# Will this change to a Trainium2 kernel pass its check?

The kernel runs 3 model parts in a row (opt, t5dec, granited) on the 8 cores of one Trainium2 chip. It is written with Tile and Bass and kept as a source tree under src/, which a build step joins into one file. The check builds it, runs it in the instruction-level simulator with the race detector on, and compares the outputs with a reference. The source before the change passes.

## The change

~~~diff
--- a/src/common/arena.py
+++ b/src/common/arena.py
@@ -1,6 +1,6 @@
 from src.common.mesh import F32, P, mybir
 KB = 1024
-ZONES = {"weights": 133 * KB, "work": 73 * KB}
+ZONES = {"weights": 125 * KB, "work": 81 * KB}
 SPARE = 14 * KB
 BANKS = {"acc": (0, 1, 5), "score": (2, 3), "turn": (4,), "mix": (6,), "stat": (7,)}
 BANK = 2 * KB
--- a/src/common/down.py
+++ b/src/common/down.py
@@ -1,5 +1,5 @@
-from src.common.matmul import cost
-from src.common.mesh import BF16, HALF, P
+from src.common.matmul import MM, MM32
+from src.common.mesh import BF16, P
 from src.common.groups import copy_to, pairs_of
 from src.common.tasks import need, work
 LOADS = 4
@@ -11,16 +11,11 @@
         names = [f"{name}{d}" for d in range(first, first + per_section)]
         yield need(*names)
         loads = [cx.stream.get(n) for n in names]
-        groups = []
-        for d, load in enumerate(loads):
-            blocks = load.shape[1] if t <= P else 1
-            for b in range(0, load.shape[1], blocks):
-                at = 4 * (first + d) + HALF * b
-                groups.append((pairs_of(cx, load[:, b : b + blocks], lambda k: hid[:, k, :], tiles), copy_to(part[:, at : at + HALF * blocks, :])))
-        cx.pipeline.run("down", groups, [P, HALF * blocks, t], [hid, *loads], [part])
+        groups = [(pairs_of(cx, load, lambda k: hid[:, k, :], tiles), copy_to(part[:, 4 * (first + d) : 4 * (first + d) + 4, :])) for d, load in enumerate(loads)]
+        cx.pipeline.run("down", groups, [P, 4, t], [hid, *loads], [part])
         for n in names:
             cx.stream.done(n)
-        yield work(4 * per_section * tiles * cost(t))
+        yield work(4 * per_section * tiles * (MM if t > 64 else MM32))
     cx.arena.give(hid)
     return part
 
--- a/src/common/exchange.py
+++ b/src/common/exchange.py
@@ -2,12 +2,13 @@
 from src.common.tasks import Step
 READY, FLIGHT, LOADED, GATED = 2.0, 3.5, 3.0, 1.5
 RATE = 16.0
-LANES = {"chunk0": 128, "chunk1": 256}
+LANES = ("chunk0", "chunk1", "chunk2")
+WIDTH = 2048
 OUTS = ("y0", "y1")
 class Lane:
-    def __init__(self, arena, name, tokens):
-        self.buffers = [arena.take(f"{name}buffer", [P, 2 * CORES * tokens], BF16) for _ in range(2)]
-        self.rows = arena.take(f"{name}rows", [CORES, 4 * tokens], BF16)
+    def __init__(self, arena, name):
+        self.buffers = [arena.take(f"{name}buffer", [P, WIDTH], BF16) for _ in range(2)]
+        self.rows = arena.take(f"{name}rows", [CORES, 512], BF16)
         self.big = self.count = 0
         self.slots = ()
     def next(self, small):
@@ -21,7 +22,7 @@
     def __init__(self, cx, stack):
         tc, arena = cx.tc, cx.arena
         self.cx, self.busy, self.eta = cx, 0.0, 0.0
-        self.lanes = {name: Lane(arena, name, tokens) for name, tokens in LANES.items()}
+        self.lanes = {name: Lane(arena, name) for name in LANES}
         self.outs = {name: tc.nc.dram_tensor(f"rows_{name}", [P, CORES, 256], BF16)[:, :, :] for name in OUTS}
         tiles = [t for lane in self.lanes.values() for t in (*lane.buffers, lane.rows)] + list(self.outs.values())
         sems = 2 * len(self.lanes) + len(self.outs)
--- a/src/common/matmul.py
+++ b/src/common/matmul.py
@@ -1,8 +1,6 @@
 from src.common.mesh import HALF
 MM = 0.067
 MM32 = 0.030
-def cost(columns):
-    return max(MM32, MM * columns / 128)
 def gathered(recv, t):
     return lambda k: recv[:, k // HALF, (k % HALF) * t : (k % HALF + 1) * t]
 
--- a/src/common/output.py
+++ b/src/common/output.py
@@ -1,23 +1,19 @@
 from src.common.exchange import OUTS
 from src.common.mesh import BF16, HALF, OWN, P
 from src.common.tasks import after, need
-def store_rows(cx, y, out, lane, patience=20.0, event=None):
+def store_rows(cx, y, out_rows, lane, patience=20.0, event=None):
     nc, arena = cx.nc, cx.arena
     if event:
         yield need(event)
-    t, blocks = min(P, y.shape[2]), -(-y.shape[2] // P)
-    mine = arena.take("mine", [t, blocks, OWN], BF16)
-    for b in range(blocks):
-        turned = arena.bank("turn", [t, HALF, P], BF16)
-        for j in range(HALF):
-            nc.tensor.transpose(turned[:, j, :], y[:, j, b * P : b * P + t], cx.consts.ident)
-        nc.vector.tensor_copy(mine[:, b, :], turned.rearrange("t j p -> t (j p)"))
-    flat = mine.rearrange("t b f -> t (b f)")
-    rows = cx.exchange.gather_out(lane, flat) if lane in OUTS else cx.exchange.gather(lane, flat)
+    t = y.shape[2]
+    turned = arena.bank("turn", [t, HALF, P], BF16)
+    for j in range(HALF):
+        nc.tensor.transpose(turned[:, j, :], y[:, j, :], cx.consts.ident)
+    mine = arena.take("mine", [t, OWN], BF16)
+    nc.vector.tensor_copy(mine, turned.rearrange("t j p -> t (j p)"))
+    rows = cx.exchange.gather_out(lane, mine) if lane in OUTS else cx.exchange.gather(lane, mine)
     arena.give(mine, y)
     yield cx.exchange.arrival()
     yield after(patience)
-    for b in range(blocks):
-        block = out[b * P : b * P + t, :].rearrange("t (r f) -> t r f", f=OWN)
-        nc.gpsimd.dma_start(out=block, in_=rows[:, :, b * OWN : (b + 1) * OWN])
+    nc.gpsimd.dma_start(out=out_rows, in_=rows.rearrange("t r f -> t (r f)"))
 
--- a/src/common/tasks.py
+++ b/src/common/tasks.py
@@ -23,8 +23,6 @@
         self.stream, self.tasks, self.events, self.clock = stream, [], set(), 0.0
     def add(self, name, steps, rank):
         self.tasks.append(Task(name, steps, rank, self.clock))
-    def rank(self, name, rank):
-        next(t for t in self.tasks if t.name == name).rank = rank
     def mark(self, event):
         self.events.add(event)
     def when(self, task):
--- a/src/opt/config.py
+++ b/src/opt/config.py
@@ -1,10 +1,11 @@
 from src.common.mesh import CORES, P, SPLIT
 LAYERS = 2
 TOKENS = 384
-CHUNKS = ((0, 128), (128, 256))
+CHUNKS = TOKENS // P
 UP = 8192 // CORES
 UP_TILES = UP // P
 EPS = 1e-5
+OUT_WINDOWS = (None, None, None)
 SHARDS = {
     "opt_w_down": (None, SPLIT, None),
     **{f"opt_{n}": (None, SPLIT) for n in ("b_q", "b_k", "b_v", "b_o", "g_m", "b_m", "b_up", "b_down")},
--- a/src/opt/entry.py
+++ b/src/opt/entry.py
@@ -3,55 +3,48 @@
 from src.common.mesh import ACT, ALU, BF16, D, F32, HALF, KT, OWN, P
 from src.common.stream import Load
 from src.common.tasks import after, need, work
-from src.opt.config import CHUNKS, EPS, TOKENS
+from src.opt.config import CHUNKS, EPS
 STATS = 512
-def blocks(c):
-    first, t = CHUNKS[c]
-    return [((first + at) // P, at) for at in range(0, t, P)]
 def loads(ins):
-    return [Load(f"opt_x{b}", ins["opt_x"][b * P : (b + 1) * P, :].rearrange("p (k f) -> p k f", f=P), (KT, P)) for b in range(TOKENS // P)]
+    return [Load(f"opt_x{c}", ins["opt_x"][c * P : (c + 1) * P, :].rearrange("p (k f) -> p k f", f=P), (KT, P)) for c in range(CHUNKS)]
 class Prompt:
     def __init__(self, cx):
-        self.cx, self.own, self.left = cx, None, len(CHUNKS)
+        self.cx, self.own, self.left = cx, None, CHUNKS
     def load_own(self):
-        self.own = self.cx.arena.take("xown", [P, TOKENS // P, OWN], BF16)
+        self.own = self.cx.arena.take("xown", [P, CHUNKS, OWN], BF16)
         mine = self.cx.ins["opt_x"][:, bass.ds(self.cx.rank * OWN, OWN)]
         self.cx.nc.gpsimd.dma_start(out=self.own, in_=mine.rearrange("(c p) f -> p c f", p=P))
     def slice(self, c):
         cx = self.cx
-        x = cx.arena.take("x", [P, HALF, CHUNKS[c][1]], F32)
-        for b, at in blocks(c):
-            turned = cx.arena.bank("turn", [P, HALF, P], BF16)
-            for j in range(HALF):
-                cx.nc.tensor.transpose(turned[:, j, :], self.own[:, b, j * P : (j + 1) * P], cx.consts.ident)
-            cx.nc.vector.tensor_copy(x[:, :, at : at + P], turned)
+        turned = cx.arena.bank("turn", [P, HALF, P], BF16)
+        for j in range(HALF):
+            cx.nc.tensor.transpose(turned[:, j, :], self.own[:, c, j * P : (j + 1) * P], cx.consts.ident)
+        x = cx.arena.take("x", [P, HALF, P], F32)
+        cx.nc.vector.tensor_copy(x, turned)
         self.left -= 1
         if not self.left:
             cx.arena.give(self.own)
         return x
     def norm(self, c):
-        h = self.cx.arena.take("h", [P, KT, CHUNKS[c][1]], BF16)
-        for b, at in blocks(c):
-            yield from self.norm_block(b, h[:, :, at : at + P])
-        return h
-    def norm_block(self, b, h):
         cx = self.cx
         nc, arena = cx.nc, cx.arena
-        yield need(f"opt_x{b}")
-        rows = cx.stream.get(f"opt_x{b}").rearrange("p k f -> p (k f)")
+        yield need(f"opt_x{c}")
+        rows = cx.stream.get(f"opt_x{c}").rearrange("p k f -> p (k f)")
         moments, scale = arena.take("moments", [P, 2]), arena.take("scale", [P, 1])
         flat = arena.take("flat", [P, KT, P], BF16)
+        out = flat.rearrange("p k f -> p (k f)")
         stats = arena.take("stats", [P, D // STATS, 6])
         for n in range(D // STATS):
             nc.vector.bn_stats(stats[:, n, :], rows[:, n * STATS : (n + 1) * STATS])
         nc.vector.bn_aggr(moments, stats.rearrange("p n s -> p (n s)"))
         inverse_root(cx, scale, moments[:, 1:2], EPS)
         yield after(3.2)
-        nc.vector.tensor_scalar(flat.rearrange("p k f -> p (k f)"), rows, moments[:, 0:1], scale, ALU.subtract, ALU.mult)
-        cx.stream.done(f"opt_x{b}")
+        nc.vector.tensor_scalar(out, rows, moments[:, 0:1], scale, ALU.subtract, ALU.mult)
+        cx.stream.done(f"opt_x{c}")
         arena.give(stats, moments, scale)
         yield after(1.0)
         yield need("first vectors")
+        h = arena.take("h", [P, KT, P], BF16)
         for half in range(2):
             tp = arena.bank(("turn", "score")[half], [P, 8, P], BF16)
             for k in range(8):
@@ -66,4 +59,5 @@
             yield work(0.6)
         arena.give(flat)
         yield after(2.0)
+        return h
 
--- a/src/opt/ffn.py
+++ b/src/opt/ffn.py
@@ -1,6 +1,6 @@
 from src.common.down import down_parts
 from src.common.layernorm import layer_norm
-from src.common.matmul import cost, gathered
+from src.common.matmul import MM, gathered
 from src.common.mesh import ACT, ALU, BF16, HALF, KT, P
 from src.common.groups import tiles_of
 from src.common.residual import add_rows, reduce_parts
@@ -17,23 +17,22 @@
         return last
     return empty
 def hidden(cx, i, recv):
-    t = recv.shape[2] // HALF
-    hid, bias = cx.arena.take("hid", [P, UP_TILES, t], BF16), cx.vec.col("opt_b_up", 0)
+    hid, bias = cx.arena.take("hid", [P, UP_TILES, P], BF16), cx.vec.col("opt_b_up", 0)
     for first in range(0, UP_TILES // HALF, 2):
         names = [f"opt{i}up{u}" for u in (first, first + 1)]
         yield need(*names)
         loads = [cx.stream.get(n) for n in names]
-        groups = [(tiles_of(cx, loads[u], 0, gathered(recv, t), KT), relu_out(cx, hid, i, first + u)) for u in range(2)]
-        cx.pipeline.run("up", groups, [P, HALF, t], [recv, *loads], [hid, bias])
+        groups = [(tiles_of(cx, loads[u], 0, gathered(recv, P), KT), relu_out(cx, hid, i, first + u)) for u in range(2)]
+        cx.pipeline.run("up", groups, [P, HALF, P], [recv, *loads], [hid, bias])
         for n in names:
             cx.stream.done(n)
-        yield work(64 * cost(t))
+        yield work(64 * MM)
     return hid
 def feed_forward(cx, i, x, lane):
     vec = cx.vec
     recv = yield from layer_norm(cx, x, lambda j: vec.col("opt_g_m", j, i), lambda j: vec.col("opt_b_m", j, i), EPS, lane)
     hid = yield from hidden(cx, i, recv)
-    part = yield from down_parts(cx, f"opt{i}down", hid, UP_TILES, x.shape[2])
+    part = yield from down_parts(cx, f"opt{i}down", hid, UP_TILES, P)
     acc = yield from reduce_parts(cx, part, lane)
     add_rows(cx, x, acc, lambda j: vec.col("opt_b_down", j, i))
     yield work(0.6)
--- a/src/opt/layer.py
+++ b/src/opt/layer.py
@@ -1,26 +1,26 @@
 from src.common.arena import SPARE
 from src.common.mesh import BF16, HALF, OWN, P
 from src.common.output import store_rows
-from src.opt.config import CHUNKS, LAYERS, TOKENS
+from src.opt.config import CHUNKS, LAYERS, OUT_WINDOWS, TOKENS
 from src.opt.ffn import feed_forward
 from src.opt.selfattn import self_attention
 def stores(cx):
-    return [(cx.arena.take("keys", [P, HALF, TOKENS], BF16), cx.arena.take("vals", [P, TOKENS // P, OWN], BF16)) for _ in range(LAYERS)]
+    return [(cx.arena.take("keys", [P, HALF, TOKENS], BF16), cx.arena.take("vals", [P, CHUNKS, OWN], BF16)) for _ in range(LAYERS)]
 def chunk(cx, c, prompt, layers):
     lane = f"chunk{c}"
     x = None
     for i in range(LAYERS):
         x = yield from self_attention(cx, i, c, x, layers[i], lane, prompt)
         yield from feed_forward(cx, i, x, lane)
+    y = cx.arena.take("y", x.shape, BF16)
+    cx.nc.vector.tensor_copy(y, x)
+    cx.arena.give(x)
+    if c == 0:
+        first = cx.arena.take("first", y.shape, BF16)
+        cx.nc.vector.tensor_copy(first, y)
     cx.tasks.mark(f"opt chunk{c}")
-    if all(f"opt chunk{b}" in cx.tasks.events for b in range(len(CHUNKS))):
+    if all(f"opt chunk{b}" in cx.tasks.events for b in range(CHUNKS)):
         cx.arena.spare = SPARE
-    first = cx.arena.take("first", x.shape, BF16) if c == 0 else None
-    if first is not None:
-        cx.nc.vector.tensor_copy(first, x)
-    y, (begin, t) = cx.arena.take("y", x.shape, BF16), CHUNKS[c]
-    cx.nc.vector.tensor_copy(y, x)
-    cx.tasks.add(f"out{c}", store_rows(cx, y, cx.outs[0][begin : begin + t, :], lane if c else "y0"), 20 + c)
-    cx.arena.give(x)
-    return first
+    cx.tasks.add(f"out{c}", store_rows(cx, y, cx.outs[0][c * P : (c + 1) * P, :], lane if c else "y0", event=OUT_WINDOWS[c]), 20 + c)
+    return None if c else first
 
--- a/src/opt/plan.py
+++ b/src/opt/plan.py
@@ -4,10 +4,9 @@
 from src.opt.config import CHUNKS, LAYERS, UP
 def loads(ins, i):
     out = []
-    uses = len(CHUNKS)
     for n in ("q", "k", "v", "o", "up"):
-        out += column_blocks(f"opt{i}{n}", ins[f"opt_w_{n}"][i], uses)
-    return out + column_pairs(f"opt{i}down", ins["opt_w_down"][i], uses)
+        out += column_blocks(f"opt{i}{n}", ins[f"opt_w_{n}"][i], CHUNKS)
+    return out + column_pairs(f"opt{i}down", ins["opt_w_down"][i], CHUNKS)
 def first_vectors(ins):
     return [(f"opt_{n}_first", 8, ins[f"opt_{n}_a"][0:1, :].rearrange("i (r f) -> (i r) f", f=OWN)) for n in "gb"]
 def late_vectors(cx):
--- a/src/opt/qkv.py
+++ b/src/opt/qkv.py
@@ -1,15 +1,13 @@
 from src.common.groups import copy_to, rows_of, tiles_of
-from src.common.matmul import cost
+from src.common.matmul import MM
 from src.common.mesh import ACT, ALU, BF16, HALF, KT, OWN, P, over
 from src.common.pipeline import ACT as ONLY_ACT
 from src.common.pipeline import DVE
 from src.common.tasks import need, work
-from src.opt.config import CHUNKS
-from src.opt.entry import blocks
 def bias_out(cx, out, pair, col):
     def empty(bank, engine):
         if engine is cx.nc.vector:
-            return engine.tensor_tensor(out, bank, over(pair, out.shape[2]), ALU.add)
+            return engine.tensor_tensor(out, bank, over(pair, P), ALU.add)
         for j in range(HALF):
             last = engine.activation(out[:, j, :], bank[:, j, :], ACT.Identity, bias=col(j))
         return last
@@ -17,23 +15,21 @@
 def project_heads(cx, i, c, recv, h, store):
     vec, w = cx.vec, cx.stream
     keys, vals = store
-    first, t = CHUNKS[c]
     yield need("vectors")
-    q = cx.arena.take("q", [P, HALF, t], BF16)
-    for out, n, engines in ((q, "q", DVE), (keys[:, :, first : first + t], "k", ONLY_ACT)):
+    q = cx.arena.take("q", [P, HALF, P], BF16)
+    for out, n, engines in ((q, "q", DVE), (keys[:, :, c * P : (c + 1) * P], "k", ONLY_ACT), (vals[:, c, :], "v", DVE)):
         load = f"opt{i}{n}0"
         yield need(load)
-        bias = vec.pair(f"opt_b_{n}", i)
-        empty = bias_out(cx, out, bias, lambda j, n=n: vec.col(f"opt_b_{n}", j, i))
-        cx.pipeline.run(n, [(tiles_of(cx, w.get(load), 0, h, KT), empty)], [P, HALF, t], [recv, w.get(load)], [out, bias], engines)
+        if n == "v":
+            group, shape, outputs = (rows_of(cx, w.get(load), h, KT), copy_to(out)), [P, OWN], [out]
+        else:
+            bias = vec.pair(f"opt_b_{n}", i)
+            empty = bias_out(cx, out, bias, lambda j, n=n: vec.col(f"opt_b_{n}", j, i))
+            group, shape, outputs = (tiles_of(cx, w.get(load), 0, h, KT), empty), [P, HALF, P], [out, bias]
+        cx.pipeline.run(n, [group], shape, [recv, w.get(load)], outputs, engines)
         w.done(load)
-        yield work(32 * cost(t))
-    load = f"opt{i}v0"
-    yield need(load)
-    groups = [(rows_of(cx, w.get(load), lambda k, at=at: h(k)[:, at : at + P], KT), copy_to(vals[:, b, :])) for b, at in blocks(c)]
-    cx.pipeline.run("v", groups, [P, OWN], [recv, w.get(load)], [vals], DVE)
-    w.done(load)
-    cx.tasks.mark(f"opt{i}keys{c}")
-    yield work(32 * cost(t))
+        if n == "v":
+            cx.tasks.mark(f"opt{i}keys{c}")
+        yield work(32 * MM)
     return q
 
--- a/src/opt/selfattn.py
+++ b/src/opt/selfattn.py
@@ -1,43 +1,41 @@
 from src.common.attention import attend
 from src.common.groups import add_to, tiles_of
 from src.common.layernorm import layer_norm
-from src.common.matmul import cost, gathered
+from src.common.matmul import MM, gathered
 from src.common.mesh import ALU, BF16, HALF, KT, P, over
 from src.common.pipeline import DVE
 from src.common.tasks import need, work
-from src.opt.config import CHUNKS, EPS
-from src.opt.entry import blocks
+from src.opt.config import EPS
 from src.opt.qkv import project_heads
 def self_attention(cx, i, c, x, store, lane, prompt):
-    arena, vec, t = cx.arena, cx.vec, CHUNKS[c][1]
+    nc, arena, vec = cx.nc, cx.arena, cx.vec
     if i == 0:
         recv = yield from prompt.norm(c)
         h = lambda k: recv[:, k, :]
     else:
         yield need("late vectors")
         recv = yield from layer_norm(cx, x, lambda j: vec.col("opt_g_a", j, i - 1), lambda j: vec.col("opt_b_a", j, i - 1), EPS, lane)
-        h = gathered(recv, t)
+        h = gathered(recv, P)
     q = yield from project_heads(cx, i, c, recv, h, store)
     if i == 0:
         arena.give(recv)
     yield need(*(f"opt{i}keys{b}" for b in range(c + 1)))
     keys, vals = store
-    send = arena.take("send", [P, HALF, t], BF16)
-    for b, at in blocks(c):
-        mix = yield from attend(cx, q[:, :, at : at + P], keys, lambda n: vals[:, n, :], b + 1, True)
-        cx.nc.vector.tensor_tensor(send[:, :, at : at + P], mix, over(vec.pair("opt_b_v", i), P), ALU.add)
-        yield work(0.07 * 4 * (b + 1))
+    mix = yield from attend(cx, q, keys, lambda b: vals[:, b, :], c + 1, True)
+    send = arena.take("send", [P, HALF, P], BF16)
+    nc.vector.tensor_tensor(send, mix, over(vec.pair("opt_b_v", i), P), ALU.add)
     got = cx.exchange.gather(lane, send.rearrange("p j t -> p (j t)"))
     arena.give(q, send)
     arrival = cx.exchange.arrival()
     if i == 0:
         x = prompt.slice(c)
+    yield work(0.07 * 4 * (c + 1))
     yield arrival
     yield need(f"opt{i}o0")
     load = cx.stream.get(f"opt{i}o0")
     bias = lambda j: vec.col("opt_b_o", j, i)
-    cx.pipeline.run("o", [(tiles_of(cx, load, 0, gathered(got, t), KT), add_to(cx, x, bias))], [P, HALF, t], [got, load], [x, bias(0)], DVE)
+    cx.pipeline.run("o", [(tiles_of(cx, load, 0, gathered(got, P), KT), add_to(cx, x, bias))], [P, HALF, P], [got, load], [x, bias(0)], DVE)
     cx.stream.done(f"opt{i}o0")
-    yield work(32 * cost(t))
+    yield work(32 * MM)
     return x
 
--- a/src/schedule.py
+++ b/src/schedule.py
@@ -36,7 +36,6 @@
     return first, rest, late
 def first_chunk(cx, prompt, stores, memory, caches):
     y0 = yield from opt_layer.chunk(cx, 0, prompt, stores)
-    cx.tasks.rank("chunk0", len(CHUNKS))
     y1 = yield from t5dec_layer.layer(cx, y0, memory, "chunk0")
     yield from granited_layer.layers(cx, y1, caches, "chunk0")
 def run(tc, ins, outs, stack):
@@ -56,7 +55,7 @@
             cx.tasks.add(group.name, group.turn(us), -1)
         stores, memory, caches = opt_layer.stores(cx), Memory(cx), Caches()
         cx.tasks.add("chunk0", first_chunk(cx, prompt, stores, memory, caches), 0)
-        for c in range(1, len(CHUNKS)):
+        for c in range(1, CHUNKS):
             cx.tasks.add(f"chunk{c}", opt_layer.chunk(cx, c, prompt, stores), c)
         cx.tasks.add("memory", memory.steps(cx), 5)
         cx.tasks.add("caches", caches.steps(cx), 10)
~~~

## Review

The diff turns LANES into three names of fixed WIDTH and changes the Lane constructor in src/common/exchange.py, so buffer sizes, row buffers and semaphore counts all move there. This read asks how Lane.next picks a buffer, what orders reuse of a lane's buffers, and how many semaphores the lanes and outputs now need.

~~~text
$ cat -n src/common/exchange.py | sed -n '1,80p'
1	from src.common.mesh import BF16, CORES, F32, GROUP, P
2	from src.common.tasks import Step
3	READY, FLIGHT, LOADED, GATED = 2.0, 3.5, 3.0, 1.5
4	RATE = 16.0
5	LANES = {"chunk0": 128, "chunk1": 256}
6	OUTS = ("y0", "y1")
7	class Lane:
8	    def __init__(self, arena, name, tokens):
9	        self.buffers = [arena.take(f"{name}buffer", [P, 2 * CORES * tokens], BF16) for _ in range(2)]
10	        self.rows = arena.take(f"{name}rows", [CORES, 4 * tokens], BF16)
11	        self.big = self.count = 0
12	        self.slots = ()
13	    def next(self, small):
14	        slot = self.slots[self.count % 2]
15	        self.count += 1
16	        if small:
17	            return self.rows, slot
18	        self.big += 1
19	        return self.buffers[self.big % 2], slot
20	class Exchange:
21	    def __init__(self, cx, stack):
22	        tc, arena = cx.tc, cx.arena
23	        self.cx, self.busy, self.eta = cx, 0.0, 0.0
24	        self.lanes = {name: Lane(arena, name, tokens) for name, tokens in LANES.items()}
25	        self.outs = {name: tc.nc.dram_tensor(f"rows_{name}", [P, CORES, 256], BF16)[:, :, :] for name in OUTS}
26	        tiles = [t for lane in self.lanes.values() for t in (*lane.buffers, lane.rows)] + list(self.outs.values())
27	        sems = 2 * len(self.lanes) + len(self.outs)
28	        self.cc = stack.enter_context(tc.collective(replica_groups=GROUP, shared_outs=tiles, sems=sems))
29	        for i, lane in enumerate(self.lanes.values()):
30	            lane.slots = self.cc.sems[2 * i : 2 * i + 2]
31	        self.out_slots = dict(zip(self.outs, self.cc.sems[2 * len(self.lanes) :]))
32	    def send(self, out, mine, slot, **pattern):
33	        inc = self.cc.remote_dma_broadcast_einops(out, mine, remote_sem=slot, **pattern)
34	        self.cc.wait_inc(slot, inc, acquire=[out])
35	        self.expect(out)
36	        return out
37	    def arrival(self):
38	        return Step(delay=self.eta - self.cx.tasks.clock)
39	    def gather(self, lane, mine):
40	        buffer, slot = self.lanes[lane].next(False)
41	        p, f = mine.shape
42	        out = buffer[0:p, 0 : CORES * f].rearrange("p (r f) -> p r f", r=CORES)
43	        return self.send(out, mine, slot, repeat="R p f -> S p R f")
44	    def gather_rows(self, lane, mine):
45	        buffer, slot = self.lanes[lane].next(True)
46	        return self.send(buffer[:, 0 : mine.shape[1]], mine, slot, repeat="R p f -> S (R p) f")
47	    def gather_both(self, lane, mine, row):
48	        buffer, slot = self.lanes[lane].next(False)
49	        p, f = mine.shape
50	        out, rows = buffer[0:p, 0 : CORES * f].rearrange("p (r f) -> p r f", r=CORES), self.lanes[lane].rows[:, 0 : 2 * row.shape[1]].bitcast(F32)
51	        inc = self.cc.remote_dma_broadcast_einops(out, mine, remote_sem=slot, repeat="R p f -> S p R f")
52	        inc += self.cc.remote_dma_broadcast_einops(rows, row, remote_sem=slot, repeat="R p f -> S (R p) f")
53	        self.cc.wait_inc(slot, inc, acquire=[out, rows])
54	        self.expect(out)
55	        return out, rows
56	    def expect(self, out):
57	        clock, stream = self.cx.tasks.clock, self.cx.stream
58	        self.busy = max(self.busy, clock + READY) + out.shape[0] * out.free_nbytes() / CORES / 1024 / RATE
59	        beside = FLIGHT + (LOADED if stream.busy > clock + READY else 0.0)
60	        self.eta = self.busy + (beside if stream.behind is None else GATED)
61	    def scatter(self, lane, parts):
62	        buffer, slot = self.lanes[lane].next(False)
63	        p, _, f = parts.shape
64	        out = buffer[0:p, 0 : CORES * f].rearrange("p (r f) -> p r f", r=CORES)
65	        return self.send(out, parts, slot, rearrange="R p S f -> S p R f")
66	    def gather_out(self, name, mine):
67	        return self.send(self.outs[name][0 : mine.shape[0]], mine, self.out_slots[name], repeat="R p f -> S p R f")
~~~

Lane.next alternates two buffers and two slots per lane, nothing in these lines orders a peer's read before the next write, and semaphores go from two lanes to three. The diff also moves the zone border in src/common/arena.py to 125 and 81 KB; this read asks how tiles are placed and given back.

~~~text
$ cat -n src/common/arena.py | sed -n '1,80p'
1	from src.common.mesh import F32, P, mybir
2	KB = 1024
3	ZONES = {"weights": 133 * KB, "work": 73 * KB}
4	SPARE = 14 * KB
5	BANKS = {"acc": (0, 1, 5), "score": (2, 3), "turn": (4,), "mix": (6,), "stat": (7,)}
6	BANK = 2 * KB
7	GRAIN = 32
8	def nbytes(shape, dtype):
9	    n = mybir.dt.size(dtype)
10	    for s in shape[1:]:
11	        n *= s
12	    return n
13	class Zone:
14	    def __init__(self, start, size):
15	        self.free, self.clock, self.low = [(start, start + size, 0)], 0, size
16	    def left(self):
17	        return sum(b - a for a, b, _ in self.free)
18	    def take(self, size, oldest):
19	        fits = [r for r in self.free if r[1] - r[0] >= size]
20	        if not fits:
21	            return None
22	        run = min(fits, key=lambda r: (r[2], r[0]) if oldest else r[0])
23	        self.free.remove(run)
24	        if run[1] - run[0] > size:
25	            self.free.append((run[0] + size, run[1], run[2]))
26	        self.low = min(self.low, self.left())
27	        return run[0]
28	    def give(self, start, size):
29	        self.clock += 1
30	        self.free.append((start, start + size, self.clock))
31	        self.free.sort()
32	        merged = [self.free[0]]
33	        for a, b, t in self.free[1:]:
34	            if merged[-1][1] == a:
35	                merged[-1] = (merged[-1][0], b, max(t, merged[-1][2]))
36	            else:
37	                merged.append((a, b, t))
38	        self.free = merged
39	class Arena:
40	    def __init__(self, tc, stack):
41	        self.sbuf = stack.enter_context(tc.sbuf_pool(name="arena", bufs=1))
42	        self.psum = stack.enter_context(tc.psum_pool(name="banks", bufs=1))
43	        self.zones, at = {}, 0
44	        for name, size in ZONES.items():
45	            self.zones[name] = Zone(at, size)
46	            at += size
47	        self.held, self.turn, self.count = {}, {}, 0
48	        self.spare = None
49	    def take(self, name, shape, dtype=F32, zone="work"):
50	        size = -(-nbytes(shape, dtype) // GRAIN) * GRAIN
51	        at = self.zones[zone].take(size, zone == "work")
52	        if at is None and self.spare is not None and self.zones["work"].left() >= size + self.spare:
53	            zone, at = "work", self.zones["work"].take(size, True)
54	        if at is None:
55	            assert zone == "weights", f"no room for {name}: {self.zones[zone].free}"
56	            return None
57	        self.count += 1
58	        tile = self.sbuf.tile(list(shape), dtype, name=f"{name}_{self.count}", offset=at)
59	        self.held[tile.tensor.name] = (zone, at, size)
60	        return tile
61	    def give(self, *tiles):
62	        for tile in tiles:
63	            zone, at, size = self.held.pop(tile.tensor.name)
64	            self.zones[zone].give(at, size)
65	    def bank(self, kind, shape, dtype=F32):
66	        n = self.turn[kind] = self.turn.get(kind, -1) + 1
67	        banks = BANKS[kind]
68	        assert nbytes(shape, dtype) <= BANK, (kind, shape)
69	        return self.psum.tile(list(shape), dtype, name=f"{kind}{n}", offset=banks[n % len(banks)] * BANK)
70	    def two_banks(self, kind):
71	        n = self.turn[kind] = len(BANKS[kind]) * (self.turn.get(kind, 0) // len(BANKS[kind]) + 1) + 1
72	        return self.psum.tile([P, 2, 512], F32, name=f"{kind}pair{n}", offset=BANKS[kind][0] * BANK)
~~~

Tiles get explicit offsets, a full work zone raises an assertion, and weights may spill into work once spare is set. From the diff, column_blocks and column_pairs now get three uses, and Arena.take can return None for weights. This read of src/common/stream.py asks when a load is issued, who releases it, and whether a smaller weights zone can stall it.

~~~text
$ cat -n src/common/stream.py | sed -n '1,80p'
1	from collections import deque
2	from dataclasses import dataclass
3	from src.common.mesh import BF16, P
4	RATE = 2150.0
5	RING = 8
6	GATED = True
7	LATE = 7.0
8	FORCED = 20
9	FIRST = 3.5
10	@dataclass
11	class Load:
12	    name: str
13	    source: object
14	    shape: tuple
15	    uses: int = 1
16	    tile: object = None
17	    there: float = 0.0
18	    @property
19	    def size(self):
20	        n = 2
21	        for s in self.shape:
22	            n *= s
23	        return n
24	class Stream:
25	    def __init__(self, tc, arena, loads):
26	        self.tc, self.nc, self.arena = tc, tc.nc, arena
27	        self.waiting, self.by_name, self.busy = deque(loads), {}, FIRST
28	        self.names, self.started = {x.name for x in loads}, 0
29	        self.behind, self.budget = None, float("inf")
30	        self.ring = [tc.alloc_semaphore(f"load{i}") for i in range(RING)]
31	    def gate(self, arrived, kb):
32	        if not GATED:
33	            return
34	        self.behind = self.arena.take("gate", [P, 1])
35	        self.nc.vector.tensor_copy(self.behind, arrived)
36	        self.budget = kb * 1024
37	    def force(self, clock):
38	        before = self.started
39	        self.budget = FORCED * 1024
40	        self.fill(clock)
41	        return self.started > before
42	    def close(self):
43	        if self.behind is not None:
44	            self.budget = 0
45	    def fill(self, clock):
46	        while self.waiting and self.budget > 0:
47	            load = self.waiting[0]
48	            if callable(load.source):
49	                load.source()
50	                self.waiting.popleft()
51	                continue
52	            load.tile = self.arena.take("w_" + load.name, [P, *load.shape], BF16, "weights")
53	            if load.tile is None:
54	                return
55	            self.waiting.popleft()
56	            self.by_name[load.name] = load
57	            if load.source is None:
58	                load.there = clock
59	                continue
60	            sem = self.ring[self.started % RING]
61	            self.started += 1
62	            self.budget -= load.size
63	            used = [load.tile] + [self.behind] * (self.behind is not None)
64	            parts = [(load.tile[:, n], x) for n, x in enumerate(load.source)] if isinstance(load.source, list) else [(load.tile, load.source)]
65	            with self.tc.tile_critical(name="w_" + load.name, done={(sem, 16 * len(parts)): used}):
66	                if self.behind is not None:
67	                    self.nc.sync.keepalive_nop([self.nc.sync.lower_ap(self.behind)])
68	                for tile, source in parts:
69	                    self.nc.sync.dma_start(out=tile, in_=source).then_inc(sem, 16)
70	            self.busy = max(self.busy, clock + (2.0 if self.behind is None else LATE)) + load.size / RATE
71	            load.there = self.busy
72	    def expected(self, name):
73	        assert name in self.names, name
74	        return self.by_name[name].there if name in self.by_name else None
75	    def get(self, name):
76	        return self.by_name[name].tile
77	    def done(self, name):
78	        load = self.by_name[name]
79	        load.uses -= 1
80	        if load.uses == 0:
~~~

A load's tile is taken in program order and its semaphore comes from an eight-entry ring under a critical section; an opt weight load with three uses reaches zero after three done calls, which three chunks supply if each calls it once. The diff changes group counts handed to cx.pipeline.run; this read asks which PSUM banks and engines a run takes, and in which order it reads and empties them.

~~~text
$ cat -n src/common/pipeline.py | sed -n '1,60p'
1	BOTH = ("vector", "scalar")
2	DVE, ACT = ("vector",), ("scalar",)
3	BANKS = 3
4	class Pipeline:
5	    def __init__(self, cx):
6	        self.cx = cx
7	        self.made = cx.tc.alloc_semaphore("made")
8	        self.emptied = {n: cx.tc.alloc_semaphore(f"emptied_{n}") for n in BOTH}
9	    def run(self, name, groups, shape, inputs, outputs, engines=BOTH):
10	        cx = self.cx
11	        nc = cx.nc
12	        banks = [cx.arena.bank("acc", shape) for _ in range(min(BANKS, len(groups)))]
13	        done = {(self.made, len(groups)): [t.tensor.ap() for t in inputs]}
14	        turn = [(self.emptied[engines[g % len(engines)]], g // len(engines) + 1) for g in range(len(groups))]
15	        for key in turn[-len(engines) :]:
16	            done[key] = [t.tensor.ap() for t in outputs]
17	        for n, bank in enumerate(banks):
18	            g = len(groups) - 1 - (len(groups) - 1 - n) % BANKS
19	            done.setdefault(turn[g], []).append(bank.tensor.ap())
20	        with cx.tc.tile_critical(name=name, done=done):
21	            for g, (multiply, empty) in enumerate(groups):
22	                bank, engine = banks[g % BANKS], getattr(nc, engines[g % len(engines)])
23	                if g >= BANKS:
24	                    nc.tensor.wait_ge(*turn[g - BANKS])
25	                multiply(bank).then_inc(self.made, 1)
26	                engine.wait_ge(self.made, g + 1)
27	                empty(bank, engine).then_inc(turn[g][0], 1)
~~~

Banks rotate through three acc banks under a critical section with made and emptied counts, and the single-group runs of the diff satisfy these lines. Lane reuse from exchange.py remains open: a lane with two users could break alternation. This grep asks which code uses each lane, the rows buffer, CHUNKS, LANES, store_rows and the removed helpers.

~~~text
$ grep -rnE 'chunk[012]|exchange\.(gather|scatter)|CHUNKS|store_rows\(|tasks\.rank|cost\(|blocks\(c|LANES|spare|\.close\(|\.gate\(' src
src/schedule.py:16:from src.opt.config import CHUNKS
src/schedule.py:39:    cx.tasks.rank("chunk0", len(CHUNKS))
src/schedule.py:40:    y1 = yield from t5dec_layer.layer(cx, y0, memory, "chunk0")
src/schedule.py:41:    yield from granited_layer.layers(cx, y1, caches, "chunk0")
src/schedule.py:58:        cx.tasks.add("chunk0", first_chunk(cx, prompt, stores, memory, caches), 0)
src/schedule.py:59:        for c in range(1, len(CHUNKS)):
src/common/down.py:23:        yield work(4 * per_section * tiles * cost(t))
src/common/output.py:4:def store_rows(cx, y, out, lane, patience=20.0, event=None):
src/common/output.py:16:    rows = cx.exchange.gather_out(lane, flat) if lane in OUTS else cx.exchange.gather(lane, flat)
src/common/arena.py:48:        self.spare = None
src/common/arena.py:52:        if at is None and self.spare is not None and self.zones["work"].left() >= size + self.spare:
src/common/rmsnorm.py:18:        self.recv, self.rows = cx.exchange.gather_both(lane, send, row)
src/common/gated_ffn.py:15:    cx.stream.gate(scale[:, 0:1], window)
src/common/gated_ffn.py:39:    cx.stream.close()
src/common/matmul.py:4:def cost(columns):
src/common/layernorm.py:24:    rows = cx.exchange.gather_rows(lane, row.rearrange("o h f -> o (h f)"))
src/common/layernorm.py:49:    recv = cx.exchange.gather(lane, send)
src/common/exchange.py:5:LANES = {"chunk0": 128, "chunk1": 256}
src/common/exchange.py:24:        self.lanes = {name: Lane(arena, name, tokens) for name, tokens in LANES.items()}
src/common/residual.py:11:    got = cx.exchange.scatter(lane, part.rearrange("p (s j) t -> p s (j t)", j=HALF))
src/t5dec/selfattn.py:15:    cx.stream.gate(scale[:, 0:1], SELF_KB)
src/t5dec/cross.py:10:    cx.stream.gate(scale[:, 0:1], CROSS_KB)
src/t5dec/layer.py:20:    cx.tasks.add("out t5", store_rows(cx, y, cx.outs[1][:, :], "y1", event="gr2 attn"), 30)
src/t5dec/heads.py:18:    cx.stream.close()
src/t5dec/heads.py:19:    got = cx.exchange.gather(lane, send.rearrange("p j t -> p (j t)"))
src/opt/selfattn.py:8:from src.opt.config import CHUNKS, EPS
src/opt/selfattn.py:12:    arena, vec, t = cx.arena, cx.vec, CHUNKS[c][1]
src/opt/selfattn.py:26:    for b, at in blocks(c):
src/opt/selfattn.py:30:    got = cx.exchange.gather(lane, send.rearrange("p j t -> p (j t)"))
src/opt/selfattn.py:41:    yield work(32 * cost(t))
src/opt/config.py:4:CHUNKS = ((0, 128), (128, 256))
src/opt/layer.py:4:from src.opt.config import CHUNKS, LAYERS, TOKENS
src/opt/layer.py:16:    if all(f"opt chunk{b}" in cx.tasks.events for b in range(len(CHUNKS))):
src/opt/layer.py:17:        cx.arena.spare = SPARE
src/opt/layer.py:21:    y, (begin, t) = cx.arena.take("y", x.shape, BF16), CHUNKS[c]
src/opt/layer.py:23:    cx.tasks.add(f"out{c}", store_rows(cx, y, cx.outs[0][begin : begin + t, :], lane if c else "y0"), 20 + c)
src/opt/plan.py:4:from src.opt.config import CHUNKS, LAYERS, UP
src/opt/plan.py:7:    uses = len(CHUNKS)
src/opt/ffn.py:30:        yield work(64 * cost(t))
src/opt/qkv.py:7:from src.opt.config import CHUNKS
(56 lines in all)
~~~

The shown lines put store_rows in src/opt/layer.py and src/t5dec/layer.py, with t5dec and granite on lane chunk0; sixteen matches were not printed, so removed helpers stay partly open. The diff drops the rank change in src/schedule.py, so this read asks what order the stream and the tasks are given there.

~~~text
$ cat -n src/schedule.py | sed -n '1,75p'
1	from src.common.arena import Arena
2	from src.common.consts import Consts
3	from src.common.context import Context
4	from src.common.exchange import Exchange
5	from src.common.pipeline import Pipeline
6	from src.common.stream import Load, Stream
7	from src.common.tasks import Chooser
8	from src.common.vectors import Group, Vectors
9	from src.granited import layer as granited_layer
10	from src.granited import plan as granited_plan
11	from src.granited.cache import Caches
12	from src.granited.config import LAYERS as GRANITED_LAYERS
13	from src.opt import entry as opt_entry
14	from src.opt import layer as opt_layer
15	from src.opt import plan as opt_plan
16	from src.opt.config import CHUNKS
17	from src.opt.entry import Prompt
18	from src.t5dec import layer as t5dec_layer
19	from src.t5dec import plan as t5dec_plan
20	from src.t5dec.memory import Memory
21	def all_loads(ins, vectors):
22	    first, second, rows = opt_plan.loads(ins, 0), opt_plan.loads(ins, 1), opt_entry.loads(ins)
23	    loads = [rows[0], first[0], Load("vector rows", vectors, ()), rows[1], first[1], rows[2], *first[2:]]
24	    loads += [*t5dec_plan.memory_loads(ins), *second, *t5dec_plan.loads(ins)]
25	    for i in range(GRANITED_LAYERS):
26	        loads += granited_plan.loads(ins, i)
27	    return loads
28	def load_vectors(cx):
29	    ins, nc = cx.ins, cx.nc
30	    first = Group(cx, "first vectors", opt_plan.first_vectors(ins))
31	    first.load(nc.scalar)
32	    rest = Group(cx, "vectors", [*opt_plan.vectors(ins), *t5dec_plan.vectors(ins), *granited_plan.vectors(ins)])
33	    late = Group(cx, "late vectors", opt_plan.late_vectors(cx))
34	    late.load(nc.gpsimd)
35	    cx.vec = Vectors((first, rest, late))
36	    return first, rest, late
37	def first_chunk(cx, prompt, stores, memory, caches):
38	    y0 = yield from opt_layer.chunk(cx, 0, prompt, stores)
39	    cx.tasks.rank("chunk0", len(CHUNKS))
40	    y1 = yield from t5dec_layer.layer(cx, y0, memory, "chunk0")
41	    yield from granited_layer.layers(cx, y1, caches, "chunk0")
42	def run(tc, ins, outs, stack):
43	    cx = Context(tc, tc.nc, ins, outs)
44	    cx.arena = Arena(tc, stack)
45	    cx.exchange = Exchange(cx, stack)
46	    with tc.manual_schedule():
47	        prompt = Prompt(cx)
48	        cx.rank = cx.nc.gpsimd.partition_id()
49	        cx.consts = Consts(cx.nc, cx.arena)
50	        cx.pipeline = Pipeline(cx)
51	        groups = load_vectors(cx)
52	        prompt.load_own()
53	        cx.stream = Stream(tc, cx.arena, all_loads(ins, lambda: groups[1].load(cx.nc.sync)))
54	        cx.tasks = Chooser(cx.stream)
55	        for group, us in zip(groups, (5.0, 13.0, 40.0)):
56	            cx.tasks.add(group.name, group.turn(us), -1)
57	        stores, memory, caches = opt_layer.stores(cx), Memory(cx), Caches()
58	        cx.tasks.add("chunk0", first_chunk(cx, prompt, stores, memory, caches), 0)
59	        for c in range(1, len(CHUNKS)):
60	            cx.tasks.add(f"chunk{c}", opt_layer.chunk(cx, c, prompt, stores), c)
61	        cx.tasks.add("memory", memory.steps(cx), 5)
62	        cx.tasks.add("caches", caches.steps(cx), 10)
63	        cx.tasks.run()
~~~

The earlier lines left open who picks the next task once chunk0 keeps rank 0, since the diff removes the rank method from src/common/tasks.py. This read asks how the scheduler orders ready tasks, how it fills or forces the stream, and under which state it would give up and stop the build.

~~~text
$ cat -n src/common/tasks.py | sed -n '1,80p'
1	from dataclasses import dataclass, field
2	LIMIT = 5000.0
3	@dataclass
4	class Step:
5	    cost: float = 0.0
6	    delay: float = 0.0
7	    need: tuple = ()
8	def work(us):
9	    return Step(cost=us)
10	def after(us):
11	    return Step(delay=us)
12	def need(*names):
13	    return Step(need=names)
14	@dataclass
15	class Task:
16	    name: str
17	    steps: object
18	    rank: int
19	    ready: float = 0.0
20	    need: tuple = field(default_factory=tuple)
21	class Chooser:
22	    def __init__(self, stream):
23	        self.stream, self.tasks, self.events, self.clock = stream, [], set(), 0.0
24	    def add(self, name, steps, rank):
25	        self.tasks.append(Task(name, steps, rank, self.clock))
26	    def rank(self, name, rank):
27	        next(t for t in self.tasks if t.name == name).rank = rank
28	    def mark(self, event):
29	        self.events.add(event)
30	    def when(self, task):
31	        at = task.ready
32	        for name in task.need:
33	            if name in self.stream.names:
34	                there = self.stream.expected(name)
35	                if there is None:
36	                    return None
37	                at = max(at, there)
38	            elif name not in self.events:
39	                return None
40	        return at
41	    def run(self):
42	        self.stream.fill(self.clock)
43	        while self.tasks:
44	            times = [(t, self.when(t)) for t in self.tasks]
45	            times = [(t, at) for t, at in times if at is not None]
46	            if not times:
47	                assert self.stream.force(self.clock), f"no task can go on: {[(t.name, t.need) for t in self.tasks]}"
48	                continue
49	            ready = [t for t, at in times if at <= self.clock]
50	            if not ready:
51	                self.clock = min(at for _, at in times)
52	                assert self.clock < LIMIT, [(t.name, t.need) for t in self.tasks]
53	                continue
54	            task = min(ready, key=lambda t: t.rank)
55	            task.need = ()
56	            try:
57	                step = next(task.steps)
58	            except StopIteration:
59	                self.tasks.remove(task)
60	                continue
61	            self.clock += step.cost
62	            task.ready, task.need = self.clock + step.delay, step.need
63	            self.stream.fill(self.clock)
~~~

schedule.py emits instructions in program order under manual_schedule; tasks.py runs the lowest ready rank and asserts when no task can go on and force starts no load, or when the clock reaches LIMIT, so chunk0 at rank 0 now goes ahead of the other chunks whenever it is ready. From Exchange.__init__ and Exchange.send, this grep asks where collective and wait_inc are defined.

~~~text
$ grep -rnE 'def wait_inc|def collective|shared_outs|def remote_dma_broadcast_einops|def tile_critical|def manual_schedule|acquire=|MAX_SEM|class Collective' lib/concourse
(library or docs, not printed)
~~~

That grep did not show Exchange's semaphore limit or which engine holds the wait: it pointed to integration.py:7088 for collective, quad_alltoall.py:747 for wait_inc, and tile_rust.pyi:667 and 849 for scheduling. The earlier grep put lane gathers in layernorm.py:24 and 49. With three chunks interleaved, does a PSUM bank stay live across a yield there?

~~~text
$ cat -n src/common/layernorm.py | sed -n '1,60p'
1	from src.common.mesh import ACT, ALU, BF16, CORES, HALF, P, middle
2	from src.common.tasks import after, work
3	def inverse_root(cx, out, variance, eps):
4	    cx.nc.scalar.activation(out, variance, ACT.Ln, bias=cx.consts.eps[eps][0 : out.shape[0], :])
5	    cx.nc.scalar.activation(out, out, ACT.Exp, scale=-0.5)
6	def split(cx, high, low, value):
7	    cx.nc.vector.tensor_copy(high, value)
8	    cx.nc.vector.tensor_tensor(low, value, high, ALU.subtract)
9	def own_sums(cx, x, lane):
10	    nc, arena, consts = cx.nc, cx.arena, cx.consts
11	    t = x.shape[2]
12	    both = arena.take("both", [P, 2, HALF, t])
13	    high, low = (arena.take("split", [P, 2, HALF, t], BF16) for _ in range(2))
14	    nc.vector.tensor_copy(both[:, 0], x)
15	    nc.scalar.activation(both[:, 1], x, ACT.Square)
16	    split(cx, high, low, both)
17	    yield after(2.0)
18	    sums = arena.bank("stat", [1, 2, t])
19	    terms = [part[:, :, j, :] for part in (high, low) for j in range(HALF)]
20	    for n, term in enumerate(terms):
21	        nc.tensor.matmul(sums, lhsT=consts.ones16, rhs=term, start=n == 0, stop=n == len(terms) - 1)
22	    row = arena.take("row", [1, 2, 2 * t], BF16)
23	    split(cx, row[:, 0], row[:, 1], sums.rearrange("o q t -> o (q t)"))
24	    rows = cx.exchange.gather_rows(lane, row.rearrange("o h f -> o (h f)"))
25	    arena.give(both, high, low, row)
26	    return rows.rearrange("r (h f) -> r h f", h=2)
27	def layer_norm(cx, x, gain, bias, eps, lane):
28	    nc, arena, consts = cx.nc, cx.arena, cx.consts
29	    t = x.shape[2]
30	    rows = yield from own_sums(cx, x, lane)
31	    arrival = cx.exchange.arrival()
32	    yield work(0.6)
33	    yield arrival
34	    means = arena.bank("stat", [P, 2 * t])
35	    for h in range(2):
36	        nc.tensor.matmul(means, lhsT=consts.mean[0:CORES, :], rhs=rows[:, h, :], start=h == 0, stop=h == 1)
37	    mean, scale = arena.take("mean", [P, t]), arena.take("scale", [P, t])
38	    c = arena.take("centered", [P, HALF, t])
39	    nc.vector.tensor_copy(mean, means[:, 0:t])
40	    nc.vector.tensor_tensor(scale, mean, mean, ALU.mult)
41	    nc.vector.tensor_tensor(scale, means[:, t:], scale, ALU.subtract)
42	    nc.vector.tensor_scalar(scale, scale, 0.0, None, ALU.max)
43	    inverse_root(cx, scale, scale, eps)
44	    nc.vector.tensor_tensor(c, x, middle(mean, HALF), ALU.subtract)
45	    nc.vector.tensor_tensor(c, c, middle(scale, HALF), ALU.mult)
46	    send = arena.take("send", [P, HALF * t], BF16)
47	    for j in range(HALF):
48	        nc.vector.tensor_scalar(send[:, j * t : (j + 1) * t], c[:, j, :], gain(j), bias(j), ALU.mult, ALU.add)
49	    recv = cx.exchange.gather(lane, send)
50	    arena.give(mean, scale, c, send)
51	    yield cx.exchange.arrival()
52	    return recv
~~~

layernorm.py keeps no stat bank across a yield: each of lines 18-23 and 34-41 empties it first; its row is 2 x 2 x 128 = 512 elements, which fits the new 512-wide rows. src/opt/selfattn.py now hands attend the whole q and adds the bias to the mix that it returns. Does attend hold the mix bank across yields three chunks could interleave?

~~~text
$ cat -n src/common/attention.py | sed -n '1,70p'
1	from src.common.mesh import HALF, HEAD, HEADS, P
2	from src.common.softmax import softmax_heads
3	from src.common.tasks import after, work
4	from src.common.turn import turn_heads
5	WIDEST = 512
6	def scores(cx, out, q, keys, head, lo, hi, diagonal):
7	    nc, consts = cx.nc, cx.consts
8	    j, low = divmod(head, 2)
9	    rows = slice(low * HEAD, (low + 1) * HEAD)
10	    plain = hi - lo - (P if diagonal else 0)
11	    if plain:
12	        nc.tensor.matmul(out[:, 0:plain], lhsT=q[rows, j, :], rhs=keys[rows, j, lo : lo + plain], start=True, stop=True)
13	    if diagonal:
14	        nc.tensor.matmul(out[:, plain:], lhsT=consts.ident, rhs=consts.causal, start=True, stop=False)
15	        nc.tensor.matmul(out[:, plain:], lhsT=q[rows, j, :], rhs=keys[rows, j, lo + plain : hi], start=False, stop=True)
16	def turn_round(cx, norm, heads, blocks):
17	    turned = turn_heads(cx, norm, blocks)
18	    cx.arena.give(norm)
19	    return turned, heads
20	def mix_heads(cx, parts, vals, blocks):
21	    mix = cx.arena.bank("mix", [P, HALF, P])
22	    for turned, heads in parts:
23	        for i, head in enumerate(heads):
24	            j, low = divmod(head, 2)
25	            for b in range(blocks):
26	                cx.nc.tensor.matmul(mix[low * HEAD : (low + 1) * HEAD, j, :], lhsT=vals(b)[:, head * HEAD : (head + 1) * HEAD],
27	                                    rhs=turned[:, i * blocks + b, :], start=b == 0, stop=b == blocks - 1)
28	        cx.arena.give(turned)
29	    return mix
30	def attend(cx, q, keys, vals, blocks, causal):
31	    arena = cx.arena
32	    cols = blocks * P
33	    n = max(1, min(2, WIDEST // cols))
34	    lows = 2 if cols <= WIDEST else 1
35	    rounds = [[[first + 2 * i + low for i in range(n)] for low in range(2)] for first in range(0, HEADS, 2 * n)]
36	    if lows == 1:
37	        rounds = [[[head]] for head in range(HEADS)]
38	    parts, last = [], None
39	    for number, heads_of_bank in enumerate(rounds):
40	        banks = []
41	        for heads in heads_of_bank:
42	            if cols > WIDEST:
43	                s = arena.two_banks(("score", "acc")[number % 2]).rearrange("p (o a) c -> p o (a c)", o=1)
44	            else:
45	                s = arena.bank("score", [P, n, cols])
46	            for i, head in enumerate(heads):
47	                for lo in range(0, cols, WIDEST):
48	                    hi = min(cols, lo + WIDEST)
49	                    scores(cx, s[:, i, lo:hi], q, keys, head, lo, hi, causal and hi == cols)
50	            banks.append((s, len(heads)))
51	        order = sum(heads_of_bank, [])
52	        norm = softmax_heads(cx, banks, cols)
53	        yield work(0.067 * len(order) * (blocks + causal))
54	        if last:
55	            parts.append(turn_round(cx, *last, blocks))
56	            yield work(0.07 * len(order) * blocks)
57	        last = norm, order
58	        if number < len(rounds) - 1:
59	            yield after(1.0 + len(order) * (0.2 + cols / 1500) if cols <= WIDEST else 1.5)
60	    yield after(2.2 + len(order) * (0.2 + cols / 1000))
61	    parts.append(turn_round(cx, *last, blocks))
62	    yield work(0.07 * len(order) * blocks)
63	    yield after(1.0)
64	    return mix_heads(cx, parts, vals, blocks)
~~~

attention.py yields with the mix bank unallocated: line 64 returns it and the new selfattn consumes it without a yield; softmax_heads emptying the score banks was not read. Sixteen matches of the earlier grep were cut, so this narrower grep asks who else in src uses the removed cost, blocks and rank helpers, or an exchange lane by name.

~~~text
$ grep -rnE 'import .*\b(cost|blocks|MM|MM32)\b|\bcost\(|tasks\.rank|["'"'"']chunk|exchange\.[a-z_]+\(lane|exchange\.(gather|scatter)|len\(CHUNKS\)|\bLANES\b' src
src/schedule.py:39:    cx.tasks.rank("chunk0", len(CHUNKS))
src/schedule.py:40:    y1 = yield from t5dec_layer.layer(cx, y0, memory, "chunk0")
src/schedule.py:41:    yield from granited_layer.layers(cx, y1, caches, "chunk0")
src/schedule.py:58:        cx.tasks.add("chunk0", first_chunk(cx, prompt, stores, memory, caches), 0)
src/schedule.py:59:        for c in range(1, len(CHUNKS)):
src/schedule.py:60:            cx.tasks.add(f"chunk{c}", opt_layer.chunk(cx, c, prompt, stores), c)
src/common/down.py:1:from src.common.matmul import cost
src/common/down.py:23:        yield work(4 * per_section * tiles * cost(t))
src/common/output.py:16:    rows = cx.exchange.gather_out(lane, flat) if lane in OUTS else cx.exchange.gather(lane, flat)
src/common/rmsnorm.py:18:        self.recv, self.rows = cx.exchange.gather_both(lane, send, row)
src/common/gated_ffn.py:2:from src.common.matmul import MM, MM32
src/common/matmul.py:4:def cost(columns):
src/common/layernorm.py:24:    rows = cx.exchange.gather_rows(lane, row.rearrange("o h f -> o (h f)"))
src/common/layernorm.py:49:    recv = cx.exchange.gather(lane, send)
src/common/exchange.py:5:LANES = {"chunk0": 128, "chunk1": 256}
src/common/exchange.py:24:        self.lanes = {name: Lane(arena, name, tokens) for name, tokens in LANES.items()}
src/common/residual.py:11:    got = cx.exchange.scatter(lane, part.rearrange("p (s j) t -> p s (j t)", j=HALF))
src/t5dec/selfattn.py:3:from src.common.matmul import MM
src/t5dec/memory.py:1:from src.common.matmul import MM
src/t5dec/heads.py:2:from src.common.matmul import MM, gathered
src/t5dec/heads.py:19:    got = cx.exchange.gather(lane, send.rearrange("p j t -> p (j t)"))
src/opt/selfattn.py:4:from src.common.matmul import cost, gathered
src/opt/selfattn.py:9:from src.opt.entry import blocks
src/opt/selfattn.py:30:    got = cx.exchange.gather(lane, send.rearrange("p j t -> p (j t)"))
src/opt/selfattn.py:41:    yield work(32 * cost(t))
src/opt/layer.py:10:    lane = f"chunk{c}"
src/opt/layer.py:16:    if all(f"opt chunk{b}" in cx.tasks.events for b in range(len(CHUNKS))):
src/opt/plan.py:7:    uses = len(CHUNKS)
src/opt/ffn.py:3:from src.common.matmul import cost, gathered
src/opt/ffn.py:30:        yield work(64 * cost(t))
src/opt/qkv.py:2:from src.common.matmul import cost
src/opt/qkv.py:8:from src.opt.entry import blocks
src/opt/qkv.py:30:        yield work(32 * cost(t))
src/opt/qkv.py:37:    yield work(32 * cost(t))
src/opt/entry.py:15:        self.cx, self.own, self.left = cx, None, len(CHUNKS)
src/granited/mix.py:1:from src.common.matmul import MM
src/granited/qkv.py:2:from src.common.matmul import MM32
src/granited/oproj.py:2:from src.common.matmul import MM32, gathered
src/granited/oproj.py:13:    got = cx.exchange.gather(lane, send.rearrange("p j t -> p (j t)"))
~~~

The complete list shows the removed helpers used in files the diff edits, with chunk lane literals in schedule.py, opt/layer.py and LANES at exchange.py:5. Zone peaks, stall and softmax remain open. For slot reuse in Exchange.send, the library grep pointed to quad_alltoall.py:747 for wait_inc. Do those lines show whether a wait counts cumulatively?

~~~text
$ cat -n lib/concourse/kernels/custom_comms/quad_alltoall.py | sed -n '740,800p'
(library or docs, not printed)
~~~

The last lines answered in part: this wait_inc forwards to a MonotonicSemaphore with an issue-order token, which suggests a cumulative count; whether tc.collective uses this class was not shown. The remaining question is how the check ends, with zone peaks, softmax_heads, the scatter reader in residual.py and the semaphore limit unread.

## Verdict

1. The change splits the 256-token chunk into two of 128, adds a third lane, moves the zone border and keeps chunk0 at rank 0.
2. Lane sizes: a gather of [128, 256] needs 8 x 256 = 2048 columns, equal to WIDTH; the layernorm.py:22 row needs 2 x 2 x 128 = 512, equal to the new rows width. Both fit.
3. Slots and buffers: Lane.next alternates them per lane. In opt, each send depends on the previous arrival (layernorm.py:24-49, the o projection, feed_forward), so a peer likely has finished message n before n+2 is sent. The final store follows the last scatter. The scatter reader in residual.py, the semaphore limit and the exact wait semantics stay open.
4. PSUM: layernorm.py empties stat before its yields; mix is allocated at attention.py:21, in mix_heads that line 64 calls, and consumed by the caller without a yield. Single-group runs satisfy pipeline.py:12-27. softmax_heads is unread, so score stays open.
5. Loads: uses become three, and three chunks each call done. schedule.py:43-63 emits in program order; later chunks run when chunk0 cannot (tasks.py:43-54), so a stall is unlikely, though unproved.
6. Removed helpers: the grep shows their users in files the diff edits.
7. The risk that weighs most is arena.py:55, no room in work. Work grows by 8 KB while lanes keep 27 KB; the peak was not summed, so this is open but likely safe. The kernel likely passes.

Forecast: passes.

## The check

~~~text
tile_stack_opt_t5dec_granited.py: 48 modules, 1534 lines
Relative error of output 0 in the simulator: 4.894e-03
Relative error of output 1 in the simulator: 6.388e-03
Relative error of output 2 in the simulator: 7.327e-03
1 passed
~~~

## What the pass rests on

The check passed, so none of the open hazards failed. exchange.py:29-30 gives each lane its own two slots, and sharing them between chunk1 and chunk2 would likely let increments of one meet waits of the other. Where does lib/concourse/tile.py describe wait_inc?

~~~text
$ grep -rnE 'def wait_inc|def collective|SemaphoreRace|MonotonicSemaphore|unused sem|shared_outs' lib/concourse/tile.py
(library or docs, not printed)
~~~

The grep pointed in tile.py to wait_inc at line 727, inside the class holding barrier_sem at 690, and to collective at 2266. This read at 727 asks how a wait on a slot counts and what it acquires.

~~~text
$ cat -n lib/concourse/tile.py | sed -n '722,801p'
(library or docs, not printed)
~~~

Those lines showed that wait_inc declares an expected gain on the slot, and that this core's later accesses of the buffers passed as acquire wait for the arrivals. With chunk2's slots replaced by chunk1's and buffers kept apart, how does the check end?

The slots of exchange.py are private to a lane, so each count on them is advanced by one chain of sends, where a message depends on the arrival before it. Giving chunk2 the two slots of chunk1, with buffers and rows still separate, takes away that privacy. Sends of two chunks' lanes then add to one count, and a fast peer's send for one chunk can stand in for a slow peer's send for the other. A wait can be met by different increments, so the race detector should report a SemaphoreRace.

~~~diff
--- a/src/common/exchange.py
+++ b/src/common/exchange.py
@@ -28,7 +28,7 @@
         sems = 2 * len(self.lanes) + len(self.outs)
         self.cc = stack.enter_context(tc.collective(replica_groups=GROUP, shared_outs=tiles, sems=sems))
         for i, lane in enumerate(self.lanes.values()):
-            lane.slots = self.cc.sems[2 * i : 2 * i + 2]
+            lane.slots = self.cc.sems[2 * min(i, 1) : 2 * min(i, 1) + 2]
         self.out_slots = dict(zip(self.outs, self.cc.sems[2 * len(self.lanes) :]))
     def send(self, out, mine, slot, **pattern):
         inc = self.cc.remote_dma_broadcast_einops(out, mine, remote_sem=slot, **pattern)
~~~

Semaphore race: the build likely succeeds and the simulator's race detector likely reports SemaphoreRace on a slot shared by chunk1 and chunk2, where increments of both lanes can meet one wait.

~~~text
tile_stack_opt_t5dec_granited.py: 48 modules, 1534 lines
E   concourse.bass_interp.WorkerRaceCondition: Worker process crashed during simulation: 1 (exit code 1), 2 (exit code 1), 3 (exit code 1), 4 (exit code 1), 5 (exit code 1), 6 (exit code 1), 7 (exit code 1), 8 (exit code 1)
E   Worker 1 raised bass_rust.SemaphoreRace: core 0 (I-1003) increments semaphore 103:collective_2_88 from 16 to 18 and is ordered neither after PE (I-13246)'s wait for it >= 16 nor after core 0 (I-836) (incremented it to 2), core 1 (I-836) (incremented it to 4), core 5 (I-836) (incremented it to 6), core 2 (I-836) (incremented it to 8), core 6 (I-836) (incremented it to 10), core 4 (I-836) (incremented it to 12), core 3 (I-836) (incremented it to 14), core 7 (I-836) (incremented it to 16), which that wait counted: on hardware it may land first and be what that wait saw instead.
E   (The other workers' errors are in this exception's `raised`, and on stderr.)
1 failed
~~~

## Why

In src/common/exchange.py, the loop at lines 29-30 of the source before the change gives each lane its own two slots, so the third lane added for chunk2 brings two more semaphores instead of using those of chunk1. The changed kernel passed. With only that assignment altered, so that chunk2 took chunk1's slots while buffers and rows stayed separate, the check raised SemaphoreRace: on collective_2_88, core 0's increment from 16 to 18 was ordered neither after PE's wait for at least 16 nor after the increments that wait had counted. The runs do not isolate the separate buffers, the moved zone border in src/common/arena.py or the dropped rank change. In these runs, separate slots for each chunk's lane held, and two chunks' lanes on the same two slots failed.

Read before the verdict: src/common/exchange.py:1-80, src/common/arena.py:1-80, src/common/stream.py:1-80, src/common/pipeline.py:1-60, src/schedule.py:1-75, src/common/tasks.py:1-80, src/common/layernorm.py:1-60, src/common/attention.py:1-70, lib/concourse/kernels/custom_comms/quad_alltoall.py:740-800.
